# Will this change to a Trainium2 kernel pass its check?

The kernel runs 3 model parts in a row (pe, gru, lumina) on the 8 cores of one Trainium2 chip. It is written with Tile and Bass and kept as a source tree under src/, which a build step joins into one file. The check builds it, runs it in the instruction-level simulator with the race detector on, and compares the outputs with a reference. The source before the change passes.

## The change

~~~diff
--- a/src/lumina/mlp.py
+++ b/src/lumina/mlp.py
@@ -38,8 +38,9 @@
             k.pe.after(k.dve, hid[j])
             inst = nc.tensor.matmul(ps, lhsT=sb.l_w_down[:, j, m * P : (m + 1) * P], rhs=sb.l_hid[:, j], start=(j == 0), stop=(j == HC - 1))
         spreads.append(reduce.spread(k, m, ps, k.pe.mark(inst)))
-    reduce.exchange(k, "ff", spreads, "h2")
-    ff, mark = reduce.total(k, "ff", BANK_SUM, [])
+        if m % reduce.HALF == reduce.HALF - 1:
+            reduce.send(k, "ff", spreads, "h2")
+    ff, mark = reduce.total(k, "ff", BANK_SUM)
     gate = mod.vector(k, GATE_M, 0, KC).unsqueeze(2).broadcast_to([P, KC, OWN])
     k.dve.after(k.pe, mark)
     k.dve.chain(nc.vector.tensor_mul(sb.l_c2[:, :, :], ff, gate))
--- a/src/lumina/output.py
+++ b/src/lumina/output.py
@@ -19,11 +19,12 @@
         nc.tensor.matmul(ps, lhsT=sb.l_w_o[:, 0, cols], rhs=sb.l_mix[:, 0], start=True, stop=False)
         mark = k.pe.mark(nc.tensor.matmul(ps, lhsT=sb.l_w_o[0:64, 1, cols], rhs=sb.l_mix[0:64, 1], start=False, stop=True))
         spreads.append(reduce.spread(k, m, ps, mark))
-    reduce.exchange(k, "att", spreads, "nall")
+        if m % reduce.HALF == reduce.HALF - 1:
+            reduce.send(k, "att", spreads, "nall")
 def finish(k, x_mark):
     nc, sb = k.nc, k.sb
     warm(k, BANK_SPARE, 10)
-    att, mark = reduce.total(k, "att", BANK_SUM, [])
+    att, mark = reduce.total(k, "att", BANK_SUM)
     gate = mod.vector(k, GATE_A, 0, KC).unsqueeze(2).broadcast_to([P, KC, OWN])
     k.dve.after(k.pe, mark)
     k.dve.chain(nc.vector.tensor_mul(sb.l_x2[:, :, :], att, gate))
@@ -37,7 +38,7 @@
         sb.k_eps[:, 1:2], BANKS_NORM, sb.l_h2[:, :, :], sb.l_g2[:, :], mod.vector(k, SHIFT_M, 0, KC), lambda i: warm(k, BANK_SPARE, (4, 8)[i]),
     )
     k.pool.after(k.dve, h2)
-    k.x.gather("h2", sb.l_h2all[:, :, :, :].rearrange("p r c t -> p r (c t)"), sb.l_h2[:, :, :].rearrange("p c t -> p (c t)"), (k.pool, "att"))
+    k.x.gather("h2", sb.l_h2all[:, :, :, :].rearrange("p r c t -> p r (c t)"), sb.l_h2[:, :, :].rearrange("p c t -> p (c t)"), (k.pool, "att1"))
     k.pe.after(k.dve, h2)
     warm(k, BANK_SPARE, 15)
     return x2_mark
--- a/src/lumina/reduce.py
+++ b/src/lumina/reduce.py
@@ -1,20 +1,24 @@
 from src.lumina.config import KC, OWN
+HALF = KC // 2
 def spread(k, m, ps, mark):
     dst, src = k.sb.l_send[:, :, m], ps.rearrange("p (s t) -> p s t", t=OWN)
     line, copy = ((k.act, k.nc.scalar.copy), (k.dve, k.nc.vector.tensor_copy))[m % 2]
     line.after(k.pe, mark)
     k.x.departed(line, k.send_free)
     return line, line.mark(copy(dst, src))
-def exchange(k, key, spreads, behind):
+def send(k, key, spreads, behind):
+    half = len(spreads) // HALF - 1
+    chunks = slice(HALF * half, HALF * (half + 1))
     for line, mark in spreads[-2:]:
         k.pool.after(line, mark)
-    k.x.scatter(key, k.sb.l_recv[:, :, :], k.sb.l_send[:, :, :, :].rearrange("p s m t -> p s (m t)"), (k.pool, behind))
-def total(k, key, bank, free):
+    dst = k.sb.l_recv[:, :, :].rearrange("p r (m t) -> p r m t", t=OWN)[:, :, chunks].rearrange("p r m t -> p r (m t)")
+    k.x.scatter(f"{key}{half}", dst, k.sb.l_send[:, :, chunks].rearrange("p s m t -> p s (m t)"), (k.pool, behind))
+def total(k, key, bank):
     ps = k.sb.bank(bank)[:, 0 : KC * OWN]
-    k.x.arrived(k.pe, key)
-    for line, mark in free:
-        k.pe.after(line, mark)
-    for r in range(8):
-        inst = k.nc.tensor.matmul(ps, lhsT=k.sb.k_ident[:, :], rhs=k.sb.l_recv[:, r], start=(r == 0), stop=(r == 7))
+    for half in range(2):
+        cols = slice(HALF * OWN * half, HALF * OWN * (half + 1))
+        k.x.arrived(k.pe, f"{key}{half}")
+        for r in range(8):
+            inst = k.nc.tensor.matmul(ps[:, cols], lhsT=k.sb.k_ident[:, :], rhs=k.sb.l_recv[:, r, cols], start=(r == 0), stop=(r == 7))
     return ps.rearrange("p (m t) -> p m t", t=OWN), k.pe.mark(inst)
 
~~~

## Review

The diff splits one exchange per key into two sends keyed att0, att1, ff0 and ff1, through k.x.scatter, k.x.arrived, k.x.departed and k.x.gather. Where are these methods defined and called, and where do the names send_free, "att", "ff", l_send and l_recv occur over the whole of src?

~~~text
$ grep -rnE 'def (scatter|gather|arrived|departed)|\.(scatter|gather|arrived|departed)\(|send_free|l_send|l_recv|"att"|"ff"|"nall"|"h2"' src
src/main.py:19:        self.up_done, self.send_free = {}, 0
src/pe/output.py:27:        k.x.arrived(k.pe, f"mix{j}")
src/pe/layer.py:42:    k.x.arrived(k.sp, "mix2")
src/pe/layer.py:60:        k.x.departed(line, k.x.sent)
src/pe/plan.py:10:    ("w_dn_tail", W_DN + DN_HEAD * 2048, (P, 32 - DN_HEAD, 1024), BF, "att", "down"),
src/pe/plan.py:18:    ("pe_qa", A0 + 29184, (P, 2, 1280), BF, "start", "att"),
src/pe/plan.py:19:    ("pe_ka", A0 + 34304, (P, 2, 1280), BF, "start", "att"),
src/pe/plan.py:20:    ("pe_va", A0 + 39424, (P, 10, 256), BF, "start", "att"),
src/pe/plan.py:27:    ("pe_PT0", A0, (P, 10, 512), BF, "att", "att"),
src/pe/plan.py:28:    ("pe_PT1", A0 + 10240, (P, 10, 512), BF, "att", "att"),
src/pe/plan.py:29:    ("pe_m2", A0 + 20480, (P, 2, 4, 2), F32, "att", "att"),
src/pe/plan.py:30:    ("pe_m1", A0 + 20608, (P, 2, 4), BF, "att", "att"),
src/pe/plan.py:31:    ("pe_ln", A0 + 20672, (P, 512), F32, "att", "att"),
src/pe/plan.py:32:    ("pe_rl", A0 + 22720, (P, 512), F32, "att", "att"),
src/pe/plan.py:33:    ("pe_mix", A0 + 24768, (P, 8, 160), BF, "att", "wo"),
src/pe/plan.py:34:    ("pe_xo", A0 + 44544, (P, 2, 1024), BF, "att", "att"),
src/pe/plan.py:35:    ("pe_xT", A0 + 52224, (P, 8, 160), BF, "att", "wo"),
src/pe/attention.py:65:        k.x.scatter(f"mix{j}", sb.pe_mixall[:, :, own : own + each], sb.pe_mix[:, :, own : own + each])
src/schedule.py:25:        k.x.arrived(k.pool, "nall")
src/schedule.py:29:        y0.arrived(k, k.sp)
src/schedule.py:36:        y1.arrived(k, k.sp)
src/schedule.py:37:        k.x.arrived(k.sp, "h2")
src/schedule.py:43:        k.x.departed(k.pool, k.x.sent)
src/schedule.py:44:        y2.arrived(k, k.sp)
src/common/stages.py:1:STAGES = ("start", "qkv", "att", "wo", "up", "down", "gru", "gru_out", "l_in", "l_qkv", "l_att", "l_wo", "l_ff", "l_down", "end")
src/common/banks.py:9:    ("max", (0, 1, 2, 3), "qkv", "att", ("tile", "q", "k")),
src/common/banks.py:10:    ("score", (4, 5), "att", "att", ()),
src/common/banks.py:11:    ("out", (6, 7), "att", "att", ()),
src/common/results.py:14:    def arrived(self, k, line):
src/common/results.py:16:            k.x.arrived(line, key)
src/common/vectors.py:16:    ("v_rows", 1792, (P, P), BF, "start", "att"),
src/common/exchange.py:8:            self.arrived(*behind)
src/common/exchange.py:14:    def gather(self, key, dst, src, behind=None):
src/common/exchange.py:16:    def scatter(self, key, dst, src, behind=None):
src/common/exchange.py:18:    def arrived(self, line, key):
src/common/exchange.py:23:    def departed(self, line, sent):
src/lumina/reduce.py:3:    dst, src = k.sb.l_send[:, :, m], ps.rearrange("p (s t) -> p s t", t=OWN)
src/lumina/reduce.py:6:    k.x.departed(line, k.send_free)
src/lumina/reduce.py:11:    k.x.scatter(key, k.sb.l_recv[:, :, :], k.sb.l_send[:, :, :, :].rearrange("p s m t -> p s (m t)"), (k.pool, behind))
src/lumina/reduce.py:14:    k.x.arrived(k.pe, key)
(57 lines in all)
~~~

The grep placed scatter, gather, arrived and departed in src/common/exchange.py lines 8 to 23, with send_free set in src/main.py line 19. How does exchange.py count arrivals and departures, and what does the behind argument wait for?

~~~text
$ cat -n src/common/exchange.py | sed -n '1,60p'
1	class Exchange:
2	    def __init__(self, tc, nc):
3	        self.tc, self.nc = tc, nc
4	        self.left, self.sent = tc.alloc_semaphore("exchange_left"), 0
5	        self.came = {}
6	    def send(self, key, dst, src, behind=None, **pattern):
7	        if behind:
8	            self.arrived(*behind)
9	        sem = self.tc.alloc_semaphore(f"came_{key}")
10	        self.nc.gpsimd.remote_dma_broadcast_einops(dst, src, sem, self.left, **pattern)
11	        self.sent += self.nc.gpsimd.remote_dma_broadcast_local_sem_inc
12	        self.came[key] = (sem, 16)
13	        return self.sent
14	    def gather(self, key, dst, src, behind=None):
15	        return self.send(key, dst, src, behind, repeat="R p f -> S p R f")
16	    def scatter(self, key, dst, src, behind=None):
17	        return self.send(key, dst, src, behind, rearrange="R p S f -> S p R f")
18	    def arrived(self, line, key):
19	        sem, value = self.came[key]
20	        if line.seen.get(key, 0) < value:
21	            line.e.wait_ge(sem, value)
22	            line.seen[key] = value
23	    def departed(self, line, sent):
24	        if line.seen.get("left", 0) < sent:
25	            line.e.wait_ge(self.left, sent)
26	            line.seen["left"] = sent
~~~

Lines 6 to 26 of exchange.py show one came semaphore per key with target 16, one shared semaphore left whose target grows per send, and behind making a line wait for an earlier key. The grep put arrived and departed calls in src/schedule.py. In which order are attention, output, MLP and send_free steps emitted there?

~~~text
$ cat -n src/schedule.py | sed -n '1,60p'
1	from concourse import mybir
2	from src.common.results import Rows
3	from src.common.sections import passage, trunk
4	from src.gru import layer as gru
5	from src.lumina import enter, plan
6	from src.lumina import layer as lumina
7	from src.lumina import mlp as mlp_of_lumina
8	from src.pe import layer as pe
9	from src.pe import mlp
10	def run(k):
11	    with k.tc.manual_schedule(engines={mybir.EngineType.SP}):
12	        stages(k)
13	def stages(k):
14	    sb = k.sb
15	    y0, y1, y2 = Rows(k, "y0", 160, 1024), Rows(k, "y1", 96, 768), Rows(k, "y2", 32, 1536)
16	    with trunk(k, "trunk"):
17	        y, entry = pe.run(k)
18	        angles = lumina.Angles(k)
19	        g, late, early = gru.run(k, entry, [lambda: None, lambda: lumina.prefetch_late(k)])
20	        x = enter.norm_and_send(k, g, late)
21	        ones = enter.blank(k)
22	        wide, narrow = mlp.rows(k, y)
23	        k.pe.after(k.dve, narrow)
24	        angles.make(k)
25	        k.x.arrived(k.pool, "nall")
26	        y0.send(k, 0, 128, sb.pe_y0n[:, 0], (k.act, wide))
27	        y0.send(k, 128, 32, sb.pe_y0n[0:32, 1], (k.dve, narrow))
28	        lumina.heads(k, angles.mark, ones)
29	        y0.arrived(k, k.sp)
30	    with passage(k, "middle", plan.MIDDLE_USE, (y1,)):
31	        y1.send(k, 64, 32, sb.g_y1[0:32, 1], (k.act, late[1]))
32	        first = early()[1]
33	        y1.send(k, 0, 64, sb.g_y1[0:64, 0], (k.act, first))
34	        k.pe.after(k.act, first)
35	        x2 = lumina.middle(k, x)
36	        y1.arrived(k, k.sp)
37	        k.x.arrived(k.sp, "h2")
38	    y0.store(k, k.outs[0], 10, 0)
39	    y1.store(k, k.outs[1], 6, 0)
40	    with passage(k, "tail", plan.TAIL_USE, (y2,)):
41	        rows = mlp_of_lumina.run(k, x2)
42	        y2.send(k, 0, 32, sb.l_yn[:, :], *rows)
43	        k.x.departed(k.pool, k.x.sent)
44	        y2.arrived(k, k.sp)
45	    y2.store(k, k.outs[2], 2, 0)
~~~

The send in exchange.py relies on gpsimd.remote_dma_broadcast_einops and on remote_dma_broadcast_local_sem_inc, whose meaning those lines do not show. Where in the library are these defined, and what do they say on destinations, shapes, queue limits and the semaphore increments?

~~~text
$ grep -rnE 'remote_dma_broadcast|remote_dma.*(limit|max|outstanding|queue|ring)' lib/concourse
(library or docs, not printed)
~~~

Schedule.py lines 30 to 45 emit lumina.middle, then mlp_of_lumina.run inside passage tail. The second grep pointed to lib/concourse/bass.py line 811 onwards and to tile.py, unread as yet. What do the lines around the first hunk of mlp.py do before the ff spreads, and do they assign send_free?

~~~text
$ cat -n src/lumina/mlp.py | sed -n '1,60p'
1	from src.common import banks
2	from src.common.names import ACT, P
3	from src.lumina import mod, reduce
4	from src.lumina.config import GATE_M, HC, KC, OWN, TOKENS
5	BANKS_GATE, BANKS_UP, BANKS_DOWN, BANK_SUM, BANKS_ROWS = (banks.of(n) for n in ("gate", "gated", "part2", "sum2", "rows2"))
6	def hidden(k):
7	    nc, sb = k.nc, k.sb
8	    silu, hid = {}, {}
9	    k.x.arrived(k.pe, "h2")
10	    for key in ("l_gate", "l_up"):
11	        k.stream.wait(k.pe, key)
12	    for j in range(HC):
13	        gate, up = sb.bank(BANKS_GATE[j % 2])[:, 0:TOKENS], sb.bank(BANKS_UP[j % 2])[:, 0:TOKENS]
14	        k.pe.after(k.act, silu.get(j - 2))
15	        for c in range(KC):
16	            inst = nc.tensor.matmul(gate, lhsT=sb.l_w_gate[:, c, j * P : (j + 1) * P], rhs=sb.l_h2all[:, :, c], start=(c == 0), stop=(c == KC - 1))
17	        k.act.after(k.pe, k.pe.mark(inst))
18	        k.act.after(k.dve, hid.get(j - 2))
19	        silu[j] = k.act.mark(nc.scalar.activation(out=sb.l_sg[:, j % 2], in_=gate, func=ACT.Silu))
20	        k.pe.after(k.dve, hid.get(j - 2))
21	        for c in range(KC):
22	            inst = nc.tensor.matmul(up, lhsT=sb.l_w_up[:, c, j * P : (j + 1) * P], rhs=sb.l_h2all[:, :, c], start=(c == 0), stop=(c == KC - 1))
23	        k.dve.after(k.pe, k.pe.mark(inst))
24	        k.dve.after(k.act, silu[j])
25	        hid[j] = k.dve.mark(nc.vector.tensor_mul(sb.l_hid[:, j], sb.l_sg[:, j % 2], up))
26	    return hid
27	def run(k, x2_mark):
28	    nc, sb = k.nc, k.sb
29	    k.send_free = k.x.sent
30	    hid = hidden(k)
31	    k.stream.wait(k.pe, "l_down")
32	    spreads = []
33	    for m in range(KC):
34	        ps = sb.bank(BANKS_DOWN[m % 4])[:, 0:TOKENS]
35	        if m >= 4:
36	            k.pe.after(*spreads[m - 4])
37	        for j in range(HC):
38	            k.pe.after(k.dve, hid[j])
39	            inst = nc.tensor.matmul(ps, lhsT=sb.l_w_down[:, j, m * P : (m + 1) * P], rhs=sb.l_hid[:, j], start=(j == 0), stop=(j == HC - 1))
40	        spreads.append(reduce.spread(k, m, ps, k.pe.mark(inst)))
41	    reduce.exchange(k, "ff", spreads, "h2")
42	    ff, mark = reduce.total(k, "ff", BANK_SUM, [])
43	    gate = mod.vector(k, GATE_M, 0, KC).unsqueeze(2).broadcast_to([P, KC, OWN])
44	    k.dve.after(k.pe, mark)
45	    k.dve.chain(nc.vector.tensor_mul(sb.l_c2[:, :, :], ff, gate))
46	    k.dve.after(k.dve, x2_mark)
47	    y = k.dve.mark(nc.vector.tensor_add(sb.l_y[:, :, :], sb.l_c2[:, :, :], sb.l_x2[:, :, :]))
48	    low, high = (sb.bank_bf(b)[0:32] for b in BANKS_ROWS)
49	    k.pe.after(k.dve, y)
50	    for c in range(KC):
51	        inst = nc.tensor.transpose((low, high)[c // 6][:, (c % 6) * P : (c % 6 + 1) * P], sb.l_y[:, c], sb.k_ident[:, :])
52	    turned, half = k.pe.mark(inst), KC * P // 2
53	    k.act.after(k.pe, turned)
54	    k.dve.after(k.pe, turned)
55	    return (
56	        (k.act, k.act.mark(nc.scalar.copy(sb.l_yn[:, 0:half], low[:, 0:half]))),
57	        (k.dve, k.dve.mark(nc.vector.tensor_copy(sb.l_yn[:, half : 2 * half], high[:, 0:half]))),
58	    )
~~~

Mlp.py line 29 sets send_free to k.x.sent before the loop, so the ff spreads wait for a count fixed before ff0 is sent. The earlier listing was cut at 40 lines and src/lumina was incomplete. Which lines in src/lumina place l_send, l_recv, l_h2all and BANK_SUM, and does any reader still name a key att or ff?

~~~text
$ grep -rnE 'l_send|l_recv|l_h2all|send_free|k\.x\.|"att|"ff|"nall"|BANK_SUM|BANK_SPARE|OWN =|KC\b.*=|TOKENS\b.*=|"(l_w_o|l_mix|l_hid|l_sg|l_h2|l_c2|l_x2)"|_USE' src/lumina
src/lumina/reduce.py:3:    dst, src = k.sb.l_send[:, :, m], ps.rearrange("p (s t) -> p s t", t=OWN)
src/lumina/reduce.py:6:    k.x.departed(line, k.send_free)
src/lumina/reduce.py:11:    k.x.scatter(key, k.sb.l_recv[:, :, :], k.sb.l_send[:, :, :, :].rearrange("p s m t -> p s (m t)"), (k.pool, behind))
src/lumina/reduce.py:14:    k.x.arrived(k.pe, key)
src/lumina/reduce.py:18:        inst = k.nc.tensor.matmul(ps, lhsT=k.sb.k_ident[:, :], rhs=k.sb.l_recv[:, r], start=(r == 0), stop=(r == 7))
src/lumina/config.py:2:TOKENS, WIDTH, HIDDEN = 256, 1536, 4096
src/lumina/config.py:3:KC, XC = WIDTH // P, 6
src/lumina/config.py:6:OWN = 32
src/lumina/output.py:6:BANKS, BANK_SUM, BANKS_NORM, BANK_SPARE = (banks.of(n) for n in ("part", "sum", "l_norm", "warm_wo2"))
src/lumina/output.py:22:    reduce.exchange(k, "att", spreads, "nall")
src/lumina/output.py:25:    warm(k, BANK_SPARE, 10)
src/lumina/output.py:26:    att, mark = reduce.total(k, "att", BANK_SUM, [])
src/lumina/output.py:37:        sb.k_eps[:, 1:2], BANKS_NORM, sb.l_h2[:, :, :], sb.l_g2[:, :], mod.vector(k, SHIFT_M, 0, KC), lambda i: warm(k, BANK_SPARE, (4, 8)[i]),
src/lumina/output.py:40:    k.x.gather("h2", sb.l_h2all[:, :, :, :].rearrange("p r c t -> p r (c t)"), sb.l_h2[:, :, :].rearrange("p c t -> p (c t)"), (k.pool, "att"))
src/lumina/output.py:42:    warm(k, BANK_SPARE, 15)
src/lumina/layer.py:4:BANK_SPARE = banks.of("warm_in")
src/lumina/layer.py:18:    warm(k, BANK_SPARE, 8)
src/lumina/mlp.py:5:BANKS_GATE, BANKS_UP, BANKS_DOWN, BANK_SUM, BANKS_ROWS = (banks.of(n) for n in ("gate", "gated", "part2", "sum2", "rows2"))
src/lumina/mlp.py:9:    k.x.arrived(k.pe, "h2")
src/lumina/mlp.py:16:            inst = nc.tensor.matmul(gate, lhsT=sb.l_w_gate[:, c, j * P : (j + 1) * P], rhs=sb.l_h2all[:, :, c], start=(c == 0), stop=(c == KC - 1))
src/lumina/mlp.py:22:            inst = nc.tensor.matmul(up, lhsT=sb.l_w_up[:, c, j * P : (j + 1) * P], rhs=sb.l_h2all[:, :, c], start=(c == 0), stop=(c == KC - 1))
src/lumina/mlp.py:29:    k.send_free = k.x.sent
src/lumina/mlp.py:41:    reduce.exchange(k, "ff", spreads, "h2")
src/lumina/mlp.py:42:    ff, mark = reduce.total(k, "ff", BANK_SUM, [])
src/lumina/project.py:32:    return k.dve.mark(nc.vector.scalar_tensor_tensor(out=sb.l_qg[:, i], in0=sb.bank(BANKS[i])[:, 0:TOKENS], scalar=vectors.col(k, gain), in1=sb.l_rs[:, i], op0=ALU.mult, op1=ALU.mult))
src/lumina/plan.py:8:    ("l_w_o", W0 + 13824, (P, 2, 1536), BF, "down", "l_wo"),
src/lumina/plan.py:11:    ("l_w_mod1", 4096, (P, 12, 256), BF, "att", "wo"),
src/lumina/plan.py:31:    ("l_recv", V0, (P, 8, 384), BF, "l_in", "l_down"),
src/lumina/plan.py:32:    ("l_h2all", V0 + 6144, (P, 8, 12, 32), BF, "l_in", "l_ff"),
src/lumina/plan.py:47:    ("l_mix", V0 + 42528, (P, 2, 256), BF, "l_att", "l_wo"),
src/lumina/plan.py:48:    ("l_send", V0 + 43552, (P, 8, 12, 32), BF, "l_wo", "l_down"),
src/lumina/plan.py:49:    ("l_x2", V0 + 18432, (P, 12, 32), F32, "l_wo", "l_down"),
src/lumina/plan.py:54:    ("l_h2", V0 + 23296, (P, 12, 32), BF, "l_wo", "l_wo"),
src/lumina/plan.py:55:    ("l_hid", V0 + 24064, (P, 4, 256), BF, "l_ff", "l_down"),
src/lumina/plan.py:56:    ("l_sg", V0 + 26112, (P, 2, 256), F32, "l_ff", "l_ff"),
src/lumina/plan.py:57:    ("l_c2", V0 + 28160, (P, 12, 32), F32, "l_down", "l_down"),
src/lumina/plan.py:61:MIDDLE_USE = (
src/lumina/plan.py:62:    "k_mats", "k_eps", "pe_y0", "g_w_o", "g_hC", "g_b_o", "g_y1", "l_mod", "l_g2", "l_recv", "l_x2", "l_xT", "l_x2b", "l_c", "l_sq2", "l_rstd",
src/lumina/plan.py:63:    "l_h2", "l_h2all",
src/lumina/plan.py:65:TAIL_USE = (
(51 lines in all)
~~~

In src/lumina no line outside reduce.py, output.py and mlp.py names the key att or ff, and config.py gives KC as 1536 over P and OWN as 32. Plan.py lines 31, 32 and 48 place l_recv, l_h2all and l_send. Which other tiles of plan.py share the bytes of l_send or l_recv, and during which stages?

~~~text
$ cat -n src/lumina/plan.py | sed -n '1,72p'
1	from src.common.names import BF, F32, P
2	from src.pe.plan import A0
3	W0 = 68608
4	V0 = 4096
5	L0, L1 = A0, A0 + 29184 + 18048
6	ROWS = (
7	    ("l_w_qkv", W0, (P, 12, 576), BF, "down", "l_qkv"),
8	    ("l_w_o", W0 + 13824, (P, 2, 1536), BF, "down", "l_wo"),
9	    ("l_w_mod0", A0 + 29184, (P, 12, 640), BF, "wo", "wo"),
10	    ("l_w_mod3", A0 + 44544, (P, 12, 128), BF, "wo", "wo"),
11	    ("l_w_mod1", 4096, (P, 12, 256), BF, "att", "wo"),
12	    ("l_w_mod2", A0 + 20736, (P, 12, 128), BF, "wo", "wo"),
13	    ("l_w_gate", W0 + 47616, (P, 12, 512), BF, "gru", "l_ff"),
14	    ("l_w_up", W0 + 59904, (P, 12, 512), BF, "gru", "l_ff"),
15	    ("l_w_down", W0 + 72192, (P, 4, 1536), BF, "gru", "l_down"),
16	    ("l_silu", 3264, (P, 12), BF, "start", "wo"),
17	    ("l_modown", 3296, (P, 9), F32, "start", "gru"),
18	    ("l_mod", 3360, (P, 8, 9), F32, "start", "end"),
19	    ("l_g1", 3648, (P, 12), F32, "start", "end"),
20	    ("l_g2", 3712, (P, 12), F32, "start", "end"),
21	    ("l_th", 3776, (P, 12), F32, "start", "gru"),
22	    ("l_c0", 3872, (P, 12), F32, "start", "gru"),
23	    ("l_n", L0, (P, 768), BF, "l_in", "l_in"),
24	    ("l_nT", L0 + 1536, (P, 6, 32), BF, "l_in", "l_in"),
25	    ("l_nall", L0 + 7680, (P, 8, 6, 32), BF, "up", "l_in"),
26	    ("l_xT", L1, (P, 6, 32), BF, "l_in", "l_wo"),
27	    ("l_angx", W0 + 84480, (P, 8, 2, 32, 2), BF, "gru", "l_in"),
28	    ("l_angn", W0 + 86528, (P, 2, 2, 32), BF, "gru", "l_in"),
29	    ("l_cosT", W0 + 86784, (P, 256), BF, "gru", "l_qkv"),
30	    ("l_sinT", W0 + 87296, (P, 256), BF, "gru", "l_qkv"),
31	    ("l_recv", V0, (P, 8, 384), BF, "l_in", "l_down"),
32	    ("l_h2all", V0 + 6144, (P, 8, 12, 32), BF, "l_in", "l_ff"),
33	    ("l_hT", V0 + 12288, (P, 12, 256), BF, "l_in", "l_qkv"),
34	    ("l_sq", V0 + 18432, (P, 3, 256), BF, "l_qkv", "l_qkv"),
35	    ("l_rs", V0 + 19968, (P, 3, 256), F32, "l_qkv", "l_qkv"),
36	    ("l_ln", V0 + 23040, (P, 3, 256), F32, "l_qkv", "l_qkv"),
37	    ("l_qg", V0 + 26112, (P, 3, 256), BF, "l_qkv", "l_qkv"),
38	    ("l_t1", V0 + 27648, (P, 3, 256), BF, "l_qkv", "l_qkv"),
39	    ("l_t2", V0 + 29184, (P, 3, 256), BF, "l_qkv", "l_qkv"),
40	    ("l_qa", V0 + 30720, (P, 3, 256), BF, "l_in", "l_att"),
41	    ("l_ka", V0 + 32256, (P, 3, 256), BF, "l_in", "l_att"),
42	    ("l_va", V0 + 33792, (P, 2, 3, 128), BF, "l_in", "l_att"),
43	    ("l_PT", V0 + 35328, (P, 3, 2, 256), BF, "l_att", "l_att"),
44	    ("l_lnr", V0 + 38400, (P, 2, 256), F32, "l_att", "l_att"),
45	    ("l_rl", V0 + 40448, (P, 2, 256), F32, "l_att", "l_att"),
46	    ("l_m2", V0 + 42496, (P, 6), BF, "l_att", "l_att"),
47	    ("l_mix", V0 + 42528, (P, 2, 256), BF, "l_att", "l_wo"),
48	    ("l_send", V0 + 43552, (P, 8, 12, 32), BF, "l_wo", "l_down"),
49	    ("l_x2", V0 + 18432, (P, 12, 32), F32, "l_wo", "l_down"),
50	    ("l_x2b", V0 + 19968, (P, 12, 32), BF, "l_wo", "l_wo"),
51	    ("l_c", V0 + 20736, (P, 12, 32), F32, "l_wo", "l_wo"),
52	    ("l_sq2", V0 + 22272, (P, 12, 32), BF, "l_wo", "l_wo"),
53	    ("l_rstd", V0 + 23040, (P, 2, 32), F32, "l_wo", "l_wo"),
54	    ("l_h2", V0 + 23296, (P, 12, 32), BF, "l_wo", "l_wo"),
55	    ("l_hid", V0 + 24064, (P, 4, 256), BF, "l_ff", "l_down"),
56	    ("l_sg", V0 + 26112, (P, 2, 256), F32, "l_ff", "l_ff"),
57	    ("l_c2", V0 + 28160, (P, 12, 32), F32, "l_down", "l_down"),
58	    ("l_y", V0 + 29696, (P, 12, 32), BF, "l_down", "end"),
59	    ("l_yn", V0 + 30464, (32, 1536), BF, "l_down", "end"),
60	)
61	MIDDLE_USE = (
62	    "k_mats", "k_eps", "pe_y0", "g_w_o", "g_hC", "g_b_o", "g_y1", "l_mod", "l_g2", "l_recv", "l_x2", "l_xT", "l_x2b", "l_c", "l_sq2", "l_rstd",
63	    "l_h2", "l_h2all",
64	)
65	TAIL_USE = (
66	    "k_mats", "l_mod", "l_recv", "l_x2", "l_h2all", "l_w_gate", "l_w_up", "l_w_down", "l_sg", "l_hid", "l_send", "l_c2", "l_y", "l_yn",
67	)
~~~

Plan.py line 48 puts l_send at V0 + 43552, past the end of l_mix at V0 + 42528 + 1024, so no listed tile shares it; l_recv at V0 + 0 to 6144 ends where l_h2all begins. The grep in lib pointed to bass.py line 811. Which access patterns and increments does the broadcast there accept for the half-width slices?

~~~text
$ cat -n lib/concourse/bass.py | sed -n '805,880p'
(library or docs, not printed)
~~~

Bass.py lines 811 to 846 pass the two access patterns through _multi_partition and forward the call to Rust; they list strict_dest, exact_deps and read_block_bytes, but show no limits, so the encoding question stands. What do the docs or the stubs say of these flags, of the bytes a scatter must move, of the semaphore supply, and of start on part of a PSUM bank?

~~~text
$ grep -rnE 'exact_deps|strict_dest|remote_dma|broadcast_einops|alloc_semaphore|number of semaphores|semaphores? (are|is) (left|free|available)|start=True|accumulat.*(bank|flag|group)' docs
(library or docs, not printed)
~~~

The docs grep pointed to docs/trainium-docs/memories/02-psum.md lines 13 to 157: a matmul with start clears the written flags, not the data, of its whole bank in the 32-partition quadrants it writes, which spoils a group still accumulating in that bank and quadrant; reduce.py closes one half before the next. Encoding limits were not shown. Where does the stub bass_core_rust.pyi, named earlier at line 162, state the rules of the broadcast?

~~~text
$ grep -rnE 'def remote_dma_broadcast_einops|strict_dest|exact_deps|read_block_bytes|multiple of (4|16|32|64|512)|descriptor.*(at most|bytes)|remote_sem|local_sem' lib/concourse/bass_core_rust.pyi
(library or docs, not printed)
~~~

The stub bass_core_rust.pyi lists the parameters at lines 284 to 313 and states no size rule there; encoding can be compared with attention.py line 65, which already scatters column slices. For the two att sends: which banks, marks and Pool waits does output.py use, and does anything in finish write l_send or l_recv?

~~~text
$ cat -n src/lumina/output.py | sed -n '1,43p'
1	from src.common import banks, norm
2	from src.common.names import ALU, P
3	from src.common.warm import warm
4	from src.lumina import mod, reduce
5	from src.lumina.config import GATE_A, KC, OWN, SHIFT_M, TOKENS, WIDTH, XC
6	BANKS, BANK_SUM, BANKS_NORM, BANK_SPARE = (banks.of(n) for n in ("part", "sum", "l_norm", "warm_wo2"))
7	def partials(k, mixed):
8	    nc, sb = k.nc, k.sb
9	    spreads = []
10	    for h in range(3):
11	        k.pe.after(k.dve, mixed[h])
12	    for i in range(2):
13	        k.stream.wait(k.pe, f"l_w_o{i}")
14	    for m in range(KC):
15	        ps = sb.bank(BANKS[m % 4])[:, 0:TOKENS]
16	        cols = slice(m * P, (m + 1) * P)
17	        if m >= 4:
18	            k.pe.after(*spreads[m - 4])
19	        nc.tensor.matmul(ps, lhsT=sb.l_w_o[:, 0, cols], rhs=sb.l_mix[:, 0], start=True, stop=False)
20	        mark = k.pe.mark(nc.tensor.matmul(ps, lhsT=sb.l_w_o[0:64, 1, cols], rhs=sb.l_mix[0:64, 1], start=False, stop=True))
21	        spreads.append(reduce.spread(k, m, ps, mark))
22	    reduce.exchange(k, "att", spreads, "nall")
23	def finish(k, x_mark):
24	    nc, sb = k.nc, k.sb
25	    warm(k, BANK_SPARE, 10)
26	    att, mark = reduce.total(k, "att", BANK_SUM, [])
27	    gate = mod.vector(k, GATE_A, 0, KC).unsqueeze(2).broadcast_to([P, KC, OWN])
28	    k.dve.after(k.pe, mark)
29	    k.dve.chain(nc.vector.tensor_mul(sb.l_x2[:, :, :], att, gate))
30	    twice = sb.l_xT[:, :, :].rearrange("p c t -> p (c t)").unsqueeze(1).broadcast_to([P, 2, XC * OWN])
31	    x2 = sb.l_x2[:, :, :].rearrange("p (two c) t -> p two (c t)", two=2)
32	    k.dve.after(k.act, x_mark)
33	    k.dve.mark(nc.vector.tensor_tensor(out=sb.l_x2b[:, :, :].rearrange("p (two c) t -> p two (c t)", two=2), in0=x2, in1=twice, op=ALU.add))
34	    x2_mark = k.dve.mark(nc.vector.tensor_tensor(out=x2, in0=x2, in1=twice, op=ALU.add))
35	    h2 = norm.short_norm(
36	        k, x2_mark, sb.l_x2[:, :, :], sb.l_x2b[:, :, :], sb.l_c[:, :, :], sb.l_sq2[:, :, :], sb.l_rstd[:, 1], sb.l_rstd[:, 0], KC, OWN, WIDTH,
37	        sb.k_eps[:, 1:2], BANKS_NORM, sb.l_h2[:, :, :], sb.l_g2[:, :], mod.vector(k, SHIFT_M, 0, KC), lambda i: warm(k, BANK_SPARE, (4, 8)[i]),
38	    )
39	    k.pool.after(k.dve, h2)
40	    k.x.gather("h2", sb.l_h2all[:, :, :, :].rearrange("p r c t -> p r (c t)"), sb.l_h2[:, :, :].rearrange("p c t -> p (c t)"), (k.pool, "att"))
41	    k.pe.after(k.dve, h2)
42	    warm(k, BANK_SPARE, 15)
43	    return x2_mark
~~~

Output.py line 22 sends once after the loop and lines 23 to 43 write neither l_send nor l_recv by name; banks cycle through four of BANKS. Total takes no free marks; its first half now waits for att0 or ff0, sent behind spreads 0 to 5, and the loop before it has made PE wait for the spreads up to 7 (output.py line 18, mlp.py line 36). Do sum or sum2 in src/common/banks.py share a bank with part or part2, still read by spreads 8 to 11?

~~~text
$ cat -n src/common/banks.py | sed -n '1,60p'
1	from src.common.stages import STAGES
2	ROWS = (
3	    ("tile", (0, 1), "start", "qkv", ()),
4	    ("q", (2,), "start", "qkv", ()),
5	    ("k", (3,), "start", "qkv", ()),
6	    ("pair", (4, 5), "start", "qkv", ()),
7	    ("v", (6,), "start", "qkv", ()),
8	    ("spare", (7,), "start", "qkv", ()),
9	    ("max", (0, 1, 2, 3), "qkv", "att", ("tile", "q", "k")),
10	    ("score", (4, 5), "att", "att", ()),
11	    ("out", (6, 7), "att", "att", ()),
12	    ("own", (2, 3), "wo", "wo", ()),
13	    ("wo", (0, 1, 2, 3), "wo", "wo", ("own",)),
14	    ("norm", (4, 5), "wo", "wo", ()),
15	    ("mod", (7,), "wo", "up", ()),
16	    ("warm_wo", (6,), "wo", "wo", ()),
17	    ("up", (0, 1, 2, 3, 6, 7, 4, 5), "up", "up", ("mod",)),
18	    ("down", (0, 1, 2, 3), "down", "down", ()),
19	    ("rows0", (4, 7), "gru_out", "gru_out", ()),
20	    ("gate_a", (0, 1), "gru", "gru", ()),
21	    ("gate_b", (2, 3), "gru", "gru", ()),
22	    ("state", (5, 6), "down", "gru", ()),
23	    ("warm_gru", (7,), "gru", "gru", ()),
24	    ("rows1_late", (0, 1), "gru_out", "gru_out", ()),
25	    ("rows1_early", (3, 4), "l_wo", "l_wo", ()),
26	    ("turn_x", (5,), "gru_out", "l_in", ()),
27	    ("turn_n", (6,), "gru_out", "l_in", ()),
28	    ("angles", (7,), "l_in", "l_in", ()),
29	    ("warm_in", (2,), "l_in", "l_in", ()),
30	    ("pack", (0, 1, 2), "l_qkv", "l_qkv", ()),
31	    ("mean", (3, 4, 5), "l_qkv", "l_qkv", ()),
32	    ("l_v", (6, 7), "l_qkv", "l_qkv", ()),
33	    ("l_score", (0, 1, 2), "l_att", "l_att", ()),
34	    ("l_max", (3, 4, 5), "l_att", "l_att", ()),
35	    ("l_out", (3, 4, 5), "l_att", "l_att", ("l_max",)),
36	    ("l_row", (6,), "l_att", "l_att", ()),
37	    ("warm_att", (7,), "l_att", "l_att", ()),
38	    ("part", (0, 1, 2, 6), "l_wo", "l_wo", ()),
39	    ("sum", (7,), "l_wo", "l_wo", ()),
40	    ("l_norm", (3, 4), "l_wo", "l_wo", ("rows1_early",)),
41	    ("warm_wo2", (5,), "l_wo", "l_wo", ()),
42	    ("gate", (0, 2), "l_ff", "l_ff", ()),
43	    ("gated", (1, 6), "l_ff", "l_ff", ()),
44	    ("part2", (3, 4, 5, 7), "l_down", "l_down", ()),
45	    ("sum2", (0,), "l_down", "l_down", ()),
46	    ("rows2", (1, 2), "l_down", "l_down", ()),
47	)
48	def checked(rows):
49	    stage, table = STAGES.index, {}
50	    for i, (name, banks, first, last, _) in enumerate(rows):
51	        for other, others, a, b, _ in rows[:i]:
52	            meet = stage(first) <= stage(b) and stage(a) <= stage(last) and set(banks) & set(others)
53	            assert not meet or other in rows[i][4], (other, name)
54	        table[name] = banks
55	    return table
56	TABLE = checked(ROWS)
57	def of(name):
58	    banks = TABLE[name]
59	    return banks[0] if len(banks) == 1 else banks
~~~

Banks.py lines 38, 39, 44 and 45 answer no: part is 0, 1, 2, 6 and sum is 7; part2 is 3, 4, 5, 7 and sum2 is 0. The early half therefore touches no bank that spreads 6 to 11 still read. Encoding of the half slices and the semaphore supply remain unproved by the lines read. Does the changed kernel pass the check?

## Verdict

1. The change replaces each 12-chunk scatter by two of 6 chunks, with keys att0, att1, ff0 and ff1, and total sums one half after each arrival.
2. Early sum, the weightiest risk: the arrival formerly followed all 12 spreads; the first half now follows spreads 0 to 5 by its arrival, and 6 and 7 by PE's waits in the loop. Banks.py lines 38-39 and 44-45 keep sum (7) off part and sum2 (0) off part2. For gate bank 0, mlp.py lines 18-25 and 38 order the old readers first. Closed.
3. PSUM: the second start=True clears flags and no data, after the first half's stop. Closed.
4. Send completeness: spreads alternate ACT and DVE, so spreads[-2:] covers 4 and 5, then 10 and 11. Closed.
5. l_send reuse: mlp.py line 29 takes k.x.sent after att0, att1 and h2. ACT and DVE wait at chunks 0 and 1, before ff0 can raise left. Closed.
6. l_recv reuse: ff waits for h2, which each core sends after its PE sums both att halves. The halves use disjoint columns. Closed.
7. The h2 gather waits for att1, sent after all spreads. Each key has its own came semaphore (exchange.py lines 9-12). Closed.
8. Encoding and semaphore supply stay open: attention.py line 65 scatters column slices, so acceptance is likely. Weighed as small.

Forecast: passes.

## The check

~~~text
tile_stack_pe_gru_lumina.py: 46 modules, 1830 lines
Relative error of output 0 in the simulator: 2.944e-03
Relative error of output 1 in the simulator: 3.911e-03
Relative error of output 2 in the simulator: 4.374e-03
1 passed
~~~

## What the pass rests on

The check answered yes: it printed 1 passed, with errors of 2.944e-03 to 4.374e-03 on the three outputs. The pass does not show what carries the safety. With sum2 placed on bank 7, the bank of chunk 11 by mlp.py line 34 and banks.py line 44, does the early first half of total collide with spread 11?

The separate bank of sum2 guards the early first half of total. That half waits for ff0, which follows spreads 0 to 5, and the loop in mlp.py makes PE wait only up to spread 7. Chunk 11 lies in bank 7, read on DVE by spread 11. With sum2 on bank 7 nothing read orders that DVE read before the first matmul of total, so a data race on PSUM should be reported. Naming part2 in the last field satisfies the assertion of checked, so the build should not refuse the table.

~~~diff
--- a/src/common/banks.py
+++ b/src/common/banks.py
@@ -42,7 +42,7 @@
     ("gate", (0, 2), "l_ff", "l_ff", ()),
     ("gated", (1, 6), "l_ff", "l_ff", ()),
     ("part2", (3, 4, 5, 7), "l_down", "l_down", ()),
-    ("sum2", (0,), "l_down", "l_down", ()),
+    ("sum2", (7,), "l_down", "l_down", ("part2",)),
     ("rows2", (1, 2), "l_down", "l_down", ()),
 )
 def checked(rows):
~~~

Data race: the race detector likely reports a RaceCondition in PSUM bank 7 between the DVE copy of spread 11 and the first PE matmul of total for ff.

~~~text
tile_stack_pe_gru_lumina.py: 46 modules, 1830 lines
E   concourse.bass_interp.WorkerRaceCondition: Worker process crashed during simulation: 1 (exit code 1), 2 (exit code 1), 4 (exit code 1), 5 (exit code 1), 6 (exit code 1), 7 (exit code 1), 8 (exit code 1)
E   Worker 1 raised bass_rust.PsumBankConflict: PSUM bank conflict (core 0): PE WRITE(psum_banks) and the earlier DVE READ(psum_banks) both use PSUM bank 7, partitions 0-31, and nothing orders them: the earlier instruction is DVE instruction #295 and engine PE is only synchronized with DVE instructions through #293. Two engines may not access one 2048-byte PSUM bank within the same 32-partition quadrant at the same time, reads included and whether or not their bytes overlap (here partitions 0-127 on DVE and 0-127 on PE): the bank is one single-ported RAM per partition and the hardware does not arbitrate. On trn2 the NEFF runs to completion and NRT reports TRAINIUM_NC_ERROR_TYPE_PSUM_COLLISION (NRT_EXEC_COMPLETED_WITH_ERR, code 1004), a colliding read can return corrupted data and a colliding Activation or DVE write is mostly dropped; measured for every pairing of a PE write, an Activation read or write and a DVE read or write in one block, clean across quadrants and across banks. Order the two with a semaphore wait, or put them on different banks. (neuron-cc's scheduler fences such p
E   Prior Instruction I-4180 : DVE TensorCopy wait:S[line_pe]>=348 out=[dt.bfloat16@timed_kernel/l_send_213_set+352:[[3072, 128], [384, 8], [1, 32]]] in=[dt.float32@psum_banks_set+3584:[[4096, 128], [1, 256]]]  update:S[line_dve]++1 layer=timed_kernel
E   Current Instruction I-4185 :  PE Matmult wait:S[came_ff0]>=16 out=[dt.float32@psum_banks_set+3584:[[4096, 128], [1, 192]]] in=[dt.bfloat16@timed_kernel/l_recv_196_set:[[3072, 128], [1, 192]], dt.bfloat16@timed_kernel/k_mats_101_set:[[512, 128], [1, 128]]] start_tensor_calc=True stop_tensor_calc=False tile_size=(128, 128) tile_position=(0, 0)  layer=timed_kernel
E   Prior READ AP: PhysicalAccessPattern(ap=[[4096, 128], [1, 256]], offset=3584, dtype=dt.float32, dynamic_ap_info=None, memref='psum_banks', memsetref='psum_banks_set', shape_register=None, bass_ap=None)
E   Current WRITE AP: PhysicalAccessPattern(ap=[[4096, 128], [1, 192]], offset=3584, dtype=dt.float32, dynamic_ap_info=None, memref='psum_banks', memsetref='psum_banks_set', shape_register=None, bass_ap=None)
E   Prior Instruction Traceback:
E     File "test_sim_stack_pe_gru_lumina.py", line 1161, in test_tile_stack_pe_gru_lumina
E       _rtest()
E     File "test_sim_stack_pe_gru_lumina.py", line 867, in test_tile_stack_pe_gru_lumina
E       _ret = tile_stack_pe_gru_lumina_kernel(tc, ins, outs)
E     File "src/main.py:35, in tile_stack_pe_gru_lumina_kernel
E       schedule__run(k)
E     File "src/schedule.py:12, in schedule__run
E       schedule__stages(k)
E     File "src/schedule.py:41, in schedule__stages
E       rows = lumina_mlp__run(k, x2)
E     File "src/lumina/mlp.py:40, in lumina_mlp__run
E       spreads.append(lumina_reduce__spread(k, m, ps, k.pe.mark(inst)))
E     File "src/lumina/reduce.py:8, in lumina_reduce__spread
E       return line, line.mark(copy(dst, src))
E   Current Instruction Traceback:
E     File "test_sim_stack_pe_gru_lumina.py", line 1161, in test_tile_stack_pe_gru_lumina
E       _rtest()
E     File "test_sim_stack_pe_gru_lumina.py", line 867, in test_tile_stack_pe_gru_lumina
E       _ret = tile_stack_pe_gru_lumina_kernel(tc, ins, outs)
E     File "src/main.py:35, in tile_stack_pe_gru_lumina_kernel
E       schedule__run(k)
E     File "src/schedule.py:12, in schedule__run
E       schedule__stages(k)
E     File "src/schedule.py:41, in schedule__stages
E       rows = lumina_mlp__run(k, x2)
E     File "src/lumina/mlp.py:43, in lumina_mlp__run
E       ff, mark = lumina_reduce__total(k, "ff", lumina_mlp__BANK_SUM)
E     File "src/lumina/reduce.py:22, in lumina_reduce__total
E       inst = k.nc.tensor.matmul(ps[:, cols], lhsT=k.sb.k_ident[:, :], rhs=k.sb.l_recv[:, r, cols], start=(r == 0), stop=(r == 7))
E   (The other workers' errors are in this exception's `raised`, and on stderr.)
1 failed
~~~

## Why

The changed kernel passed. In src/lumina/reduce.py the first half of total for ff waits on came_ff0, whose send follows spreads 0 to 5, while the loop in src/lumina/mlp.py makes PE wait for spreads up to 7. src/common/banks.py gives sum2 bank 0 and part2 banks 3, 4, 5 and 7, so this early sum writes no bank that spreads 8 to 11 read. With sum2 on bank 7 the check failed with PsumBankConflict: PE's first matmul of total and the DVE copy of spread 11 were unordered. The runs do not isolate the att side, send_free or the reuse of l_recv.

Here an early sum on a bank still read by an unordered spread failed, while sums on a bank apart from the spreads held, whether ordered after all spreads or only some.

Read before the verdict: src/common/exchange.py:1-60, src/schedule.py:1-60, src/lumina/mlp.py:1-60, src/lumina/plan.py:1-72, lib/concourse/bass.py:805-880, src/lumina/output.py:1-43, src/common/banks.py:1-60.
